# Will this change to a Trainium2 kernel pass its check?

The kernel runs 3 model parts in a row (pe, gru, lumina) on the 8 cores of one Trainium2 chip. It is written with Tile and Bass and kept as a source tree under src/, which a build step joins into one file. The check builds it, runs it in the instruction-level simulator with the race detector on, and compares the outputs with a reference. The source before the change passes.

## The change

~~~diff
--- a/src/lumina/attention.py
+++ b/src/lumina/attention.py
@@ -6,7 +6,6 @@
     nc, sb = k.nc, k.sb
     maxima, rows, probs, done = {}, {}, {}, {}
     turns[2].hold(k.pe)
-    k.pe.after(k.act, v)
     for h in range(HEADS):
         ps = sb.bank(BANKS_MAX[h])
         for t in range(TILES):
@@ -24,6 +23,7 @@
             inst = nc.tensor.matmul(ps[:, t * TOKENS : (t + 1) * TOKENS], lhsT=sb.l_ka[:, h, t * P : (t + 1) * P], rhs=sb.l_qa[:, h], start=True, stop=True)
         k.act.after(k.pe, k.pe.mark(inst))
         probs[h] = k.act.mark(nc.scalar.activation(out=sb.l_PT[:, h].rearrange("p t n -> p (t n)"), in_=ps, func=ACT.Exp, scale=SCALE))
+    k.pe.after(k.act, v)
     row(0)
     row(1)
     score(0)
--- a/src/lumina/enter.py
+++ b/src/lumina/enter.py
@@ -43,7 +43,7 @@
     return angles.spread(k, [(sb.l_angn[:, i], out[:, :].rearrange("p (c s b) -> p s c b", s=2, b=16)) for i, out in enumerate((sb.l_cosT, sb.l_sinT))])
 def blank_rows(k):
     k.pool.after(k.pool, k.pool.n)
-    k.pool.mark(k.nc.gpsimd.memset(k.sb.l_mix[64:128, 1], 0.0))
+    return k.pool.mark(k.nc.gpsimd.memset(k.sb.l_mix[64:128, 1], 0.0))
 def blank(k):
     nc, sb = k.nc, k.sb
     k.pool.after(k.pe, k.down_done)
--- a/src/lumina/plan.py
+++ b/src/lumina/plan.py
@@ -67,12 +67,4 @@
     ("l_y", V0 + 29696, (P, 12, 32), BF, "l_down", "end"),
     ("l_yn", V0 + 30464, (32, 1536), BF, "l_down", "end"),
 )
-AFTER_TRUNK = ("l_recv", "l_h2all", "l_rsall", "l_u", "l_bgu", "l_PT", "l_lnr", "l_rl", "l_m2", "l_send", "l_x2", "l_x2b", "l_c", "l_sq2", "l_rstd", "l_h2", "l_hid", "l_sg", "l_y", "l_yn", "g_yT")
-def trunk_use(rows):
-    return [row[0] for row in rows if row[0] not in AFTER_TRUNK]
-HEADS_USE = ("k_mats", "k_minus", "v_cols", "pe_x2", "pe_y0", "g_hT", "g_w_o", "g_b_o", "g_yT", "l_qa", "l_ka", "l_va", "l_m2", "l_PT", "l_lnr", "l_rl", "l_mix", "l_w_o", "l_send", "l_recv")
-END_USE = (
-    "k_mats", "k_eps", "v_cols", "w_dn_last", "pe_hid", "pe_x2", "pe_y0", "pe_y0n", "g_yT", "g_y1", "l_mod", "l_g2", "l_recv", "l_x2", "l_xT", "l_x2b", "l_c",
-    "l_sq2", "l_rstd", "l_h2", "l_h2all", "l_rsall", "l_w_gate", "l_w_up", "l_w_down", "l_sh2", "l_bgu", "l_u", "l_sg", "l_hid", "l_send", "l_y", "l_yn",
-)
 
--- a/src/schedule.py
+++ b/src/schedule.py
@@ -5,7 +5,7 @@
 from src.common.warm import warm
 from src.gru import layer as gru
 from src.gru.output import rows as rows_of
-from src.lumina import enter, fold, plan, project
+from src.lumina import enter, fold, project
 from src.lumina import layer as lumina
 from src.lumina import mlp as mlp_of_lumina
 from src.pe import layer as pe
@@ -17,7 +17,7 @@
     sb = k.sb
     y0, y0_last, y1 = Rows(k, "y0", 10, 768), Rows(k, "y0_last", 10, 256), Rows(k, "y1", 6, 768)
     y2 = [Rows(k, "y2a", 2, 768), Rows(k, "y2b", 2, 768)]
-    with passage(k, "trunk", plan.trunk_use(sb.rows), (), (y0, y1)):
+    with passage(k, "all", [row[0] for row in sb.rows], (y0, y1), (y0_last, *y2)):
         y, entry, angles = pe.run(k)
         angles.spread(k)
         ones, folded, y0_rows = enter.blank(k), fold.Fold(k), mlp.RowsOf(k, y, banks.of("rows0"))
@@ -37,29 +37,25 @@
         seventh.some(20)
         k.pe.after(k.act, narrow)
         project.seed(k, folded, (1,))
-        enter.blank_rows(k)
+        blanked = enter.blank_rows(k)
         k.x.arrived(k.pool, "nall")
         wide_rows, narrow_rows = (0, sb.pe_y0n[:, 0, 0:768], (k.act, wide)), (8, sb.pe_y0n[0:32, 1, 0:768], (k.act, narrow))
         k.x.to_first([y0.pieces(k, wide_rows, narrow_rows), y1.pieces(k, (4, sb.g_y1[0:32, 1], (k.act, last)))])
-        for out in (y0, y1):
-            out.sent(k)
         turns, v = project.run(k, folded, angles.mark, ones, seventh.some)
-    early = gru.Early(k, g)
-    with passage(k, "heads", plan.HEADS_USE):
+        early, shifted = gru.Early(k, g), []
+        k.pe.after(k.pool, blanked)
         lumina.weigh_heads(k, turns, v, early, lambda: mlp.output_chunk(k, y, 7, seventh.ps, seventh.mark))
-    shifted = []
-    sixth = mlp.LateChunk(k, 6, banks.of("down_late"), [(k.dve, k.dve.n)])
-    def send_early():
-        free = (k.act, k.act.n), (k.dve, k.dve.n)
-        mark = early.rows()
-        shifted.append(mlp_of_lumina.shift_columns(k, free))
-        sixth.some(16)
-        k.x.arrived(k.pool, "att1")
-        k.x.to_first([y1.pieces(k, (0, sb.g_y1[0:64, 0], mark))])
-    def send_rows(part, rows, *ready):
-        k.x.to_first([y2[part].pieces(k, (0, rows, *ready))])
-        y2[part].sent(k)
-    with passage(k, "end", plan.END_USE, (y0, y1), (y0_last, *y2)):
+        sixth = mlp.LateChunk(k, 6, banks.of("down_late"), [(k.dve, k.dve.n)])
+        def send_early():
+            free = (k.act, k.act.n), (k.dve, k.dve.n)
+            mark = early.rows()
+            shifted.append(mlp_of_lumina.shift_columns(k, free))
+            sixth.some(16)
+            k.x.arrived(k.pool, "att1")
+            k.x.to_first([y1.pieces(k, (0, sb.g_y1[0:64, 0], mark))])
+        def send_rows(part, rows, *ready):
+            k.x.to_first([y2[part].pieces(k, (0, rows, *ready))])
+            y2[part].sent(k)
         x2 = lumina.middle(k, x, send_early, sixth.some)
         mlp.output_chunk(k, y, 6, sixth.ps, sixth.mark)
         wide, narrow = mlp.late_rows(k, y, banks.of("rows0_late"))
~~~

## Review

The change merges the passages trunk, heads and end of src/schedule.py into one passage named all, and moves one wait in attention.py. What does src/schedule.py read in full before the change, and which calls surround each passage?

~~~text
$ cat -n src/schedule.py | sed -n '1,80p'
1	from concourse import mybir
2	from src.common import banks, tables
3	from src.common.results import Rows
4	from src.common.sections import passage
5	from src.common.warm import warm
6	from src.gru import layer as gru
7	from src.gru.output import rows as rows_of
8	from src.lumina import enter, fold, plan, project
9	from src.lumina import layer as lumina
10	from src.lumina import mlp as mlp_of_lumina
11	from src.pe import layer as pe
12	from src.pe import mlp
13	def run(k):
14	    with k.tc.manual_schedule(engines={mybir.EngineType.SP}):
15	        stages(k)
16	def stages(k):
17	    sb = k.sb
18	    y0, y0_last, y1 = Rows(k, "y0", 10, 768), Rows(k, "y0_last", 10, 256), Rows(k, "y1", 6, 768)
19	    y2 = [Rows(k, "y2a", 2, 768), Rows(k, "y2b", 2, 768)]
20	    with passage(k, "trunk", plan.trunk_use(sb.rows), (), (y0, y1)):
21	        y, entry, angles = pe.run(k)
22	        angles.spread(k)
23	        ones, folded, y0_rows = enter.blank(k), fold.Fold(k), mlp.RowsOf(k, y, banks.of("rows0"))
24	        weights = lumina.Late(k)
25	        g, late = gru.run(k, entry, weights.beside, folded, angles.make)
26	        x, free = enter.norm_and_send(k, g, late, lambda: y0_rows.turn(range(3)))
27	        weights.behind()
28	        folded.scale()
29	        folded.weights()
30	        last = rows_of(k, sb.l_xT[:, 0:6], (k.dve, x), banks.of("rows1_late"), sb.g_y1[:, 1], k.act)
31	        y0_rows.turn(range(3, 6))
32	        wide, narrow = y0_rows.copy(slice(0, 768))
33	        for line, mark in free:
34	            k.pe.after(line, mark)
35	        project.seed(k, folded, (0,))
36	        seventh = mlp.LateChunk(k, 7, banks.of("down_last"), [(k.act, last)])
37	        seventh.some(20)
38	        k.pe.after(k.act, narrow)
39	        project.seed(k, folded, (1,))
40	        enter.blank_rows(k)
41	        k.x.arrived(k.pool, "nall")
42	        wide_rows, narrow_rows = (0, sb.pe_y0n[:, 0, 0:768], (k.act, wide)), (8, sb.pe_y0n[0:32, 1, 0:768], (k.act, narrow))
43	        k.x.to_first([y0.pieces(k, wide_rows, narrow_rows), y1.pieces(k, (4, sb.g_y1[0:32, 1], (k.act, last)))])
44	        for out in (y0, y1):
45	            out.sent(k)
46	        turns, v = project.run(k, folded, angles.mark, ones, seventh.some)
47	    early = gru.Early(k, g)
48	    with passage(k, "heads", plan.HEADS_USE):
49	        lumina.weigh_heads(k, turns, v, early, lambda: mlp.output_chunk(k, y, 7, seventh.ps, seventh.mark))
50	    shifted = []
51	    sixth = mlp.LateChunk(k, 6, banks.of("down_late"), [(k.dve, k.dve.n)])
52	    def send_early():
53	        free = (k.act, k.act.n), (k.dve, k.dve.n)
54	        mark = early.rows()
55	        shifted.append(mlp_of_lumina.shift_columns(k, free))
56	        sixth.some(16)
57	        k.x.arrived(k.pool, "att1")
58	        k.x.to_first([y1.pieces(k, (0, sb.g_y1[0:64, 0], mark))])
59	    def send_rows(part, rows, *ready):
60	        k.x.to_first([y2[part].pieces(k, (0, rows, *ready))])
61	        y2[part].sent(k)
62	    with passage(k, "end", plan.END_USE, (y0, y1), (y0_last, *y2)):
63	        x2 = lumina.middle(k, x, send_early, sixth.some)
64	        mlp.output_chunk(k, y, 6, sixth.ps, sixth.mark)
65	        wide, narrow = mlp.late_rows(k, y, banks.of("rows0_late"))
66	        warm(k, banks.of("warm_wo2"), 5)
67	        tables.use(k, tables.SILU)
68	        k.x.arrived(k.pool, "h2b")
69	        y0_last.spread(k, (0, sb.pe_y0n[:, 0, 768:1024], (k.act, wide)), (8, sb.pe_y0n[0:32, 1, 768:1024], (k.act, narrow)))
70	        for out in (y0, y1):
71	            out.arrived(k, k.sp)
72	        k.x.arrived(k.sp, "h2b")
73	        mlp_of_lumina.run(k, x2, shifted[0], (k.act, narrow), send_rows)
74	        y0_last.off(k, k.pool)
75	        k.x.departed(k.pool, k.x.so_far())
76	    y0.store(k, k.outs[0], slice(0, 768), (k.nc.sync,) * 2)
77	    y1.store(k, k.outs[1])
78	    with passage(k, "wide", (), (y0_last,)):
79	        y0_last.arrived(k, k.sp)
80	    y0_last.store(k, k.outs[0], slice(768, 1024))
~~~

The listing shows three source passages besides trunk: heads, end and wide. What does passage do with uses, rows and sends?

~~~text
$ cat -n src/common/sections.py | sed -n '1,60p'
1	from contextlib import contextmanager
2	@contextmanager
3	def passage(k, name, uses, rows=(), sends=()):
4	    lines = (k.pe, k.act, k.dve, k.pool) if uses else ()
5	    done = {(r.got, 1): [r.buf[:, :, :]] for r in rows}
6	    if uses:
7	        fin = k.tc.alloc_semaphore(f"fin_{name}")
8	        done[fin, len(lines)] = k.sb.whole(uses)
9	        done |= {(r.out, 1): [r.buf[:, :, :]] for r in sends}
10	    with k.tc.tile_critical(name=name, done=done):
11	        yield
12	        for line in lines:
13	            line.after(line, line.n)
14	            line.e.nop().then_inc(fin, 1)
~~~

The change moves the PE wait on v in weigh_heads from ahead of the maxima to ahead of the rows. What does src/lumina/attention.py order with it?

~~~text
$ cat -n src/lumina/attention.py | sed -n '1,75p'
1	from src.common import banks, softmax
2	from src.common.names import ACT, AXIS, P
3	from src.lumina.config import HEADS, SCALE, TILES, TOKENS
4	BANKS_MAX, BANKS_ROW, BANKS_SCORE, BANKS_OUT = (banks.of(n) for n in ("l_max", "l_row", "l_score", "l_out"))
5	def run(k, turns, v, beside, idle, spare):
6	    nc, sb = k.nc, k.sb
7	    maxima, rows, probs, done = {}, {}, {}, {}
8	    turns[2].hold(k.pe)
9	    k.pe.after(k.act, v)
10	    for h in range(HEADS):
11	        ps = sb.bank(BANKS_MAX[h])
12	        for t in range(TILES):
13	            inst = nc.tensor.matmul(ps[:, t * TOKENS : (t + 1) * TOKENS], lhsT=sb.l_qa[:, h, t * P : (t + 1) * P], rhs=sb.l_ka[:, h], start=True, stop=True)
14	        k.dve.after(k.pe, k.pe.mark(inst))
15	        maxima[h] = k.dve.mark(nc.vector.reduce_max(out=sb.l_m2[:, 2 * h : 2 * h + 2], in_=ps.rearrange("p (t n) -> p t n", t=TILES), axis=AXIS.X))
16	    ring = softmax.Pass(BANKS_ROW)
17	    def row(h):
18	        copier = (k.act, k.act, k.dve)[h]
19	        rows[h] = copier, softmax.max_rows(k, sb.l_m2[:, 2 * h : 2 * h + 2], maxima[h], TILES, ring, sb.l_qa[64:65, h], copier)
20	    def score(h):
21	        ps = sb.bank(BANKS_SCORE[h])
22	        k.pe.after(*rows[h])
23	        for t in range(TILES):
24	            inst = nc.tensor.matmul(ps[:, t * TOKENS : (t + 1) * TOKENS], lhsT=sb.l_ka[:, h, t * P : (t + 1) * P], rhs=sb.l_qa[:, h], start=True, stop=True)
25	        k.act.after(k.pe, k.pe.mark(inst))
26	        probs[h] = k.act.mark(nc.scalar.activation(out=sb.l_PT[:, h].rearrange("p t n -> p (t n)"), in_=ps, func=ACT.Exp, scale=SCALE))
27	    row(0)
28	    row(1)
29	    score(0)
30	    row(2)
31	    spare()
32	    spared = k.dve.n
33	    score(1)
34	    score(2)
35	    for h in range(HEADS):
36	        k.pe.after(k.dve, spared if h == HEADS - 1 else maxima[h])
37	        beside(h)
38	        for t in range(TILES):
39	            done[h] = softmax.value_unit(k, sb.bank(BANKS_OUT[h])[:, 0:TOKENS], sb.l_va[:, t, h], sb.l_PT[:, h, t], probs[h], t == 0, t == TILES - 1)
40	    idle()
41	    mixed = {}
42	    for group in ((0, 1), (2,)):
43	        slot = group[0] // 2
44	        for h in group:
45	            mine, sums = softmax.halves(h == 1)
46	            k.act.after(k.pe, done[h])
47	            inst = softmax.log(k, sb.l_lnr[mine, slot], sb.bank(BANKS_OUT[h])[sums, 0:TOKENS])
48	        k.act.chain(inst)
49	        rows = slice(0, 64 * len(group))
50	        k.dve.after(k.act, k.act.mark(softmax.inverse(k, sb.l_rl[rows, slot], sb.l_lnr[rows, slot])))
51	        for h in group:
52	            mine = softmax.halves(h == 1)[0]
53	            k.dve.after(k.pe, done[h])
54	            mixed[h] = k.dve.mark(nc.vector.tensor_mul(sb.l_mix[mine, h // 2], sb.bank(BANKS_OUT[h])[mine, 0:TOKENS], sb.l_rl[mine, slot]))
55	    return mixed
~~~

PSUM banks are picked by name. Which names share a bank with l_max, l_row, l_score, l_out and down_late?

~~~text
$ cat -n src/common/banks.py | sed -n '1,75p'
1	from src.common.stages import STAGES
2	ROWS = (
3	    ("tile", (0, 1), "start", "qkv", ()),
4	    ("q", (2,), "start", "qkv", ()),
5	    ("k", (3,), "start", "qkv", ()),
6	    ("pair", (4, 5), "start", "qkv", ()),
7	    ("v", (6,), "start", "qkv", ()),
8	    ("spare", (7,), "start", "qkv", ()),
9	    ("max", (0, 1, 2), "att", "att", ()),
10	    ("max_first", (1, 2, 3, 4), "att", "att", ("max",)),
11	    ("score", (3, 4, 5), "att", "att", ("max_first",)),
12	    ("out", (6, 7), "att", "att", ()),
13	    ("own", (1, 2), "att", "att", ("max", "max_first")),
14	    ("wo0", (0,), "att", "att", ("max",)),
15	    ("norm0", (1, 2), "att", "att", ("max", "max_first", "own")),
16	    ("wo1", (0,), "wo", "wo", ()),
17	    ("norm1", (1, 2), "wo", "wo", ()),
18	    ("up0", (3, 4, 0, 1), "wo", "up", ("wo1", "norm1")),
19	    ("wo2", (5,), "wo", "wo", ()),
20	    ("norm2", (6, 7), "wo", "wo", ()),
21	    ("up", (2, 5, 6, 7), "up", "up", ()),
22	    ("down", (0, 1, 2, 3), "down", "down", ()),
23	    ("rows0", (4, 7), "gru_out", "gru_out", ()),
24	    ("gate_rx", (0, 1), "gru", "gru", ()),
25	    ("gate_z", (2, 3), "gru", "gru", ()),
26	    ("gate_h", (4,), "gru", "gru", ()),
27	    ("state", (5, 6), "down", "gru", ()),
28	    ("warm_gru", (7,), "gru", "gru", ()),
29	    ("shift", (7, 3), "gru", "gru", ("gate_z", "warm_gru")),
30	    ("angles", (1,), "gru", "gru", ("gate_rx",)),
31	    ("late", (1, 3), "gru", "gru_out", ("gate_rx", "gate_z", "shift", "angles")),
32	    ("norm_x", (0, 2), "gru_out", "l_in", ()),
33	    ("rows1_late", (5,), "gru_out", "l_in", ()),
34	    ("down_last", (5,), "l_in", "l_qkv", ("rows1_late",)),
35	    ("warm_in", (3,), "l_in", "l_in", ()),
36	    ("pack", (0, 1, 2), "l_qkv", "l_qkv", ()),
37	    ("mean", (3, 4), "l_qkv", "l_qkv", ()),
38	    ("l_v", (6, 7), "l_qkv", "l_qkv", ()),
39	    ("l_score", (0, 1, 2), "l_att", "l_att", ()),
40	    ("l_max", (3, 4, 6), "l_att", "l_att", ()),
41	    ("l_out", (3, 4, 5), "l_att", "l_att", ("l_max",)),
42	    ("l_row", (7, 2), "l_att", "l_att", ("l_score",)),
43	    ("warm_att", (7,), "l_att", "l_att", ("l_row",)),
44	    ("early", (7,), "l_att", "l_att", ("l_row", "warm_att")),
45	    ("part", (0, 1, 2, 6), "l_wo", "l_wo", ()),
46	    ("sum", (7, 0), "l_wo", "l_wo", ("part",)),
47	    ("rows1_early", (2,), "l_wo", "l_wo", ("part",)),
48	    ("l_norm", (3, 4), "l_wo", "l_wo", ()),
49	    ("down_late", (5,), "l_wo", "l_wo", ()),
50	    ("shift2", (6,), "l_wo", "l_wo", ("part",)),
51	    ("warm_wo2", (6,), "l_wo", "l_wo", ("part", "shift2")),
52	    ("rows0_late", (7,), "l_wo", "l_wo", ("sum",)),
53	    ("gate", (0, 2, 3, 5), "l_ff", "l_ff", ()),
54	    ("gated", (1, 6, 4, 7), "l_ff", "l_ff", ()),
55	    ("part2", (0, 1, 2, 6), "l_down", "l_down", ()),
56	    ("sum2", (3, 4), "l_down", "l_down", ()),
57	    ("rows2", (5, 7, 0, 1), "l_down", "l_down", ("part2",)),
58	)
59	def checked(rows):
60	    stage, table = STAGES.index, {}
61	    for i, (name, banks, first, last, _) in enumerate(rows):
62	        for other, others, a, b, _ in rows[:i]:
63	            meet = stage(first) <= stage(b) and stage(a) <= stage(last) and set(banks) & set(others)
64	            assert not meet or other in rows[i][4], (other, name)
65	        table[name] = banks
66	    return table
67	TABLE = checked(ROWS)
68	def of(name):
69	    banks = TABLE[name]
70	    return banks[0] if len(banks) == 1 else banks
~~~

The value v and the turns come from project.run. On which engine and at which instruction is v marked?

~~~text
$ cat -n src/lumina/project.py | sed -n '1,80p'
1	from src.common import banks, consts, norm, rope, vectors
2	from src.common.names import ACT, ALU, P
3	from src.lumina.config import EPS, TOKENS, XC
4	BANKS, BANKS_MEAN, BANKS_V = banks.of("pack"), banks.of("mean"), banks.of("l_v")
5	def packs(k):
6	    sb, low, high = k.sb, slice(0, 64), slice(64, 128)
7	    return (
8	        ("lumina_gq", [(low, sb.l_qa[0:64, 0], k.act), (high, sb.l_qa[0:64, 1], k.act)]),
9	        ("lumina_gqk", [(low, sb.l_qa[0:64, 2], k.act), (high, sb.l_ka[0:64, 0], k.act)]),
10	        ("lumina_gk", [(low, sb.l_ka[0:64, 1], k.act), (high, sb.l_ka[0:64, 2], k.dve)]),
11	    )
12	def seed(k, fold, tiles):
13	    for i in range(3) if 0 in tiles else ():
14	        fold.seed(k.sb.bank(BANKS[i])[:, 0:TOKENS], i * P, P, True)
15	    for t in tiles:
16	        fold.seed(k.sb.bank(BANKS_V[t])[:, 0:192], 384, 192, False)
17	def product(k, i, fold):
18	    nc, sb = k.nc, k.sb
19	    ps = sb.bank(BANKS[i])[:, 0:TOKENS]
20	    for c in range(XC):
21	        k.pe.after(k.dve, fold.folded[0, c])
22	        inst = nc.tensor.matmul(ps, lhsT=sb.l_w_qkv[:, c, i * P : (i + 1) * P], rhs=sb.l_nall[:, :, c], start=False, stop=(c == XC - 1), skip_group_check=True)
23	    raw = k.pe.mark(inst)
24	    k.act.after(k.pe, raw)
25	    return raw, k.act.mark(nc.scalar.activation(out=sb.l_sq[:, i], in_=ps, func=ACT.Square))
26	def head_norm(k, i, raw, square, gain):
27	    nc, sb = k.nc, k.sb
28	    ms = sb.bank(BANKS_MEAN[i % 2])[:, 0:TOKENS]
29	    k.pe.after(k.act, square)
30	    mean = k.pe.mark(nc.tensor.matmul(ms, lhsT=sb.k_head[:, :], rhs=sb.l_sq[:, i], start=True, stop=True))
31	    m = norm.root(k, BANKS_MEAN[i % 2], TOKENS, mean, 1, consts.eps(k, EPS), sb.l_ln[:, i], sb.l_rs[:, i])
32	    k.dve.after(k.pe, raw)
33	    k.dve.after(k.act, m)
34	    return k.dve.mark(nc.vector.scalar_tensor_tensor(out=sb.l_qg[:, i], in0=sb.bank(BANKS[i])[:, 0:TOKENS], scalar=vectors.col(k, gain), in1=sb.l_rs[:, i], op0=ALU.mult, op1=ALU.mult))
35	def values(k, fold, t):
36	    nc, sb = k.nc, k.sb
37	    ps = sb.bank(BANKS_V[t])[:, 0:192]
38	    for c in range(XC):
39	        k.pe.after(k.dve, fold.folded[1, c])
40	        for i in range(4):
41	            rows = ps[32 * i : 32 * i + 32]
42	            inst = nc.tensor.matmul(rows, lhsT=sb.l_nall[:, 4 * t + i, c], rhs=sb.l_w_qkv[:, c, 384:576], start=False, stop=(c == XC - 1), skip_group_check=True)
43	    return k.pe.mark(inst)
44	def keep_values(k, t, mark):
45	    nc, sb = k.nc, k.sb
46	    ps = sb.bank(BANKS_V[t])[:, 0:192]
47	    k.act.after(k.pe, mark)
48	    for head in range(3):
49	        at = 64 * (head % 2)
50	        inst = nc.scalar.copy(sb.l_va[:, t, head, at : at + 64], ps[:, 64 * head : 64 * head + 64])
51	    return k.act.mark(inst)
52	def turn(k, i, mark):
53	    return rope.add(k, mark, BANKS[i], TOKENS, k.sb.l_t1[:, i], k.sb.l_t2[:, i], packs(k)[i][1])
54	def angled(k, i, normed):
55	    sb = k.sb
56	    return rope.products(k, sb.l_qg[:, i], (k.dve, normed), sb.l_cosT[:, :], sb.l_sinT[:, :], sb.l_t1[:, i], sb.l_t2[:, i], None)
57	def run(k, fold, tables, ones, fill):
58	    gains = [gain for gain, _ in packs(k)]
59	    k.dve.after(k.act, tables)
60	    k.act.after(k.pool, ones)
61	    k.x.arrived(k.pe, "nall")
62	    raws, squares, marks, turns = {}, {}, {}, {}
63	    for i in range(2):
64	        raws[i], squares[i] = product(k, i, fold)
65	    marks[0] = angled(k, 0, head_norm(k, 0, raws[0], squares[0], gains[0]))
66	    raws[2], squares[2] = product(k, 2, fold)
67	    marks[1] = angled(k, 1, head_norm(k, 1, raws[1], squares[1], gains[1]))
68	    v0 = values(k, fold, 0)
69	    marks[2] = angled(k, 2, head_norm(k, 2, raws[2], squares[2], gains[2]))
70	    v1 = values(k, fold, 1)
71	    turns[0] = turn(k, 0, marks[0])
72	    turns[1] = turn(k, 1, marks[1])
73	    keep_values(k, 0, v0)
74	    fill(6)
75	    turns[2] = turn(k, 2, marks[2])
76	    fill(6)
77	    return turns, keep_values(k, 1, v1)
~~~

weigh_heads and middle run in the passages that merge. What does each do first?

~~~text
$ cat -n src/lumina/layer.py | sed -n '1,80p'
1	from src.lumina import attention, enter, load, output
2	def prefetch_early(k):
3	    for key, out, in_ in load.output_weights(k):
4	        k.stream.push(key, out, in_, [(k.pe, k.up_done[7])])
5	class Late:
6	    def __init__(self, k):
7	        self.k, self.free, self.loads = k, [(k.pe, k.down_done)], load.mlp_weights(k)
8	    def beside(self):
9	        for key, pieces in self.loads[:2]:
10	            self.k.stream.pieces(key, pieces, self.free, 4)
11	    def behind(self):
12	        self.k.x.off(self.k.sp, "nall")
13	        for key, pieces in self.loads[2:]:
14	            self.k.stream.pieces(key, pieces, self.free, 4)
15	class Angles:
16	    def __init__(self, k):
17	        self.batch, self.mark = enter.load_angles(k), None
18	    def spread(self, k):
19	        self.turn = enter.spread_angles(k, self.batch)
20	    def make(self):
21	        self.mark = self.turn()
22	def weigh_heads(k, turns, v, early, spare):
23	    mixed = attention.run(k, turns, v, early.seed, early.make, spare)
24	    early.keep()
25	    output.partials(k, mixed)
26	def middle(k, x, idle, fill):
27	    return output.finish(k, x, idle, fill)
~~~

The middle stage calls output.finish. Which waits stand in front of its first reads and sends, and is l_mix on Pool waited for?

~~~text
$ cat -n src/lumina/output.py | sed -n '1,80p'
1	from src.common import banks, consts, norm
2	from src.common.names import P
3	from src.common.warm import warm
4	from src.lumina import mod, reduce
5	from src.lumina.config import EPS, GATE_A, KC, OWN, PARTS, TOKENS, WIDTH
6	BANKS, BANKS_SUM, BANKS_NORM, BANK_SPARE = (banks.of(n) for n in ("part", "sum", "l_norm", "warm_wo2"))
7	def partials(k, mixed):
8	    nc, sb = k.nc, k.sb
9	    spreads, banks_of = [], lambda m: sb.bank(BANKS[m % 4])[:, 0:TOKENS]
10	    for i in range(2):
11	        k.stream.wait(k.pe, f"l_w_o{i}")
12	    def product(m, chunk):
13	        if m >= 4 and chunk == 0:
14	            k.pe.after(*spreads[m - 4])
15	        for h in ((0, 1), (2,))[chunk]:
16	            k.pe.after(k.dve, mixed[h])
17	        w = sb.l_w_o[:, chunk, m * P : (m + 1) * P]
18	        return nc.tensor.matmul(banks_of(m), lhsT=w, rhs=sb.l_mix[:, chunk], start=chunk == 0, stop=chunk == 1)
19	    for m in range(4):
20	        product(m, 0)
21	    for m in range(KC):
22	        if m >= 4:
23	            product(m, 0)
24	        mark = k.pe.mark(product(m, 1))
25	        spreads.append(reduce.spread(k, m, banks_of(m), mark))
26	        reduce.send(k, "att", spreads, "nall")
27	def finish(k, x_mark, idle, fill):
28	    nc, sb = k.nc, k.sb
29	    idle()
30	    parts = []
31	    k.dve.after(k.dve, x_mark)
32	    for part, chunks in enumerate(PARTS):
33	        x2 = sb.l_x2[:, chunks]
34	        reduce.gated(k, "att", part, BANKS_SUM[part], GATE_A, x2)
35	        rounded = k.dve.mark(nc.vector.tensor_add(sb.l_x2b[:, chunks], x2, sb.l_xT[:, chunks]))
36	        x2_mark = k.dve.mark(nc.vector.tensor_add(x2, x2, sb.l_xT[:, chunks]))
37	        parts += [(sb.l_x2b[:, m], k.dve, rounded) for m in range(chunks.start, chunks.stop)]
38	    total = norm.sums(k, parts, BANKS_NORM[0], OWN)
39	    def gather(part, mark):
40	        chunks = PARTS[part]
41	        k.pool.after(k.dve, mark)
42	        k.x.gather(f"h2{'ab'[part]}", sb.l_h2all[:, :, chunks].rearrange("p r c t -> p r (c t)"), sb.l_h2[:, chunks].rearrange("p c t -> p (c t)"), (k.pool, "att1"))
43	    steps = norm.split_norm(
44	        k, x2_mark, sb.l_x2[:, :, :], total, sb.l_c[:, :, :], sb.l_sq2[:, :, :], sb.l_rstd[:, 1], sb.l_rstd[:, 0], KC, OWN, WIDTH,
45	        consts.eps(k, EPS), BANKS_NORM, sb.l_h2[:, :, :], sb.l_g2[:, :], PARTS, gather,
46	    )
47	    next(steps)
48	    warm(k, BANK_SPARE, 3)
49	    k.pool.after(k.act, norm.finish(steps))
50	    k.x.gather("root", sb.l_rsall[:, :, :], sb.l_rstd[:, 0])
51	    fill()
52	    return x2_mark
~~~

gru.Early is now built inside the merged passage. What does it set up, and what do keep and rows wait for?

~~~text
$ cat -n src/gru/layer.py | sed -n '1,80p'
1	from src.common import banks, tables
2	from src.common.lines import Batch
3	from src.common.warm import warm
4	from src.gru import load, output, state, steps
5	def prefetch(k, between):
6	    up, first = k.up_done, load.input_weights(k)
7	    between = [(key, [(out, in_)]) for key, out, in_ in between]
8	    for items, mark in ((first[:3], k.wo_done), (first[3:], up[0]), (load.recurrent_weights(k), up[3]), (between, up[7]), (load.output_weights(k), up[7])):
9	        for key, parts in items:
10	            k.stream.pieces(key, parts, [(k.pe, mark), (k.pool, k.x2_moved), (k.dve, k.x2_read)])
11	def small_loads(k, free):
12	    batch = Batch(k.tc, "gru_small")
13	    for line, mark in free:
14	        k.pool.after(line, mark)
15	    load.small(k, batch)
16	    return batch
17	class Entry:
18	    def __init__(self, k, small):
19	        self.k, self.g, self.small, self.blank = k, steps.Steps(), small, state.blank(k)
20	    def chunk(self, c, mark):
21	        if c == 0:
22	            state.first(self.k, self.g, self.small, self.blank)
23	        self.last = mark
24	def run(k, entry, start, fold, angles):
25	    g, late = entry.g, output.Output(k, 2, 1, banks.of("late"))
26	    def seed():
27	        k.pe.after(k.act, fold.rows)
28	        warm(k, banks.of("warm_gru"), 2)
29	        late.seed()
30	    def beside(parts):
31	        return lambda: [part() for part in parts]
32	    fills = {3: (fold.scale, fold.scale), 4: (fold.scale, fold.scale), 5: (fold.scale, fold.keep_shift)}
33	    steps.run(k, g, entry.last, {0: start, 4: beside((angles, fold.shift)), 5: seed}, fills)
34	    tables.use(k, tables.ATTENTION)
35	    return g, late
36	class Early:
37	    def __init__(self, k, g):
38	        self.k, self.g, self.part = k, g, output.Output(k, 0, 2, (banks.of("early"),))
39	    def seed(self, i):
40	        self.part.seed((i,))
41	    def make(self):
42	        self.made = self.part.add(self.g, 0)
43	    def keep(self):
44	        k = self.k
45	        k.act.after(k.pe, self.made)
46	        self.kept = k.act.mark(k.nc.scalar.copy(k.sb.g_yT[:, :, :], self.part.banks[0]))
47	    def rows(self):
48	        k = self.k
49	        return k.act, output.rows(k, k.sb.g_yT[:, :, :], (k.act, self.kept), banks.of("rows1_early"), k.sb.g_y1[:, 0], k.act)
~~~

The partials call reduce.spread and reduce.send. Which engine reads each part bank, in which order, and what does send make Pool wait for?

~~~text
$ grep -rnE . src/lumina/reduce.py
1:from src.common.names import P
2:from src.lumina import mod
3:from src.lumina.config import OWN, PARTS
4:def count(part):
5:    return PARTS[part].stop - PARTS[part].start
6:def spread(k, m, ps, mark):
7:    dst, src = k.sb.l_send[:, :, m], ps.rearrange("p (s t) -> p s t", t=OWN)
8:    line, copy = ((k.act, k.nc.scalar.copy), (k.dve, k.nc.vector.tensor_copy))[m % 2]
9:    line.after(k.pe, mark)
10:    k.x.departed(line, k.send_free)
11:    return line, line.mark(copy(dst, src))
12:def send(k, key, spreads, behind):
13:    for i, chunks in enumerate(PARTS):
14:        if len(spreads) == chunks.stop:
15:            for line, mark in spreads[-2:]:
16:                k.pool.after(line, mark)
17:            dst = k.sb.l_recv[:, :, :].rearrange("p r (m t) -> p r m t", t=OWN)[:, :, chunks].rearrange("p r m t -> p r (m t)")
18:            k.x.scatter(f"{key}{i}", dst, k.sb.l_send[:, :, chunks].rearrange("p s m t -> p s (m t)"), (k.pool, behind))
19:def total(k, key, part, bank):
20:    cols, n = slice(PARTS[part].start * OWN, PARTS[part].stop * OWN), count(part) * OWN
21:    ps = k.sb.bank(bank)[:, 0:n]
22:    k.x.arrived(k.pe, f"{key}{part}")
23:    for r in range(8):
24:        inst = k.nc.tensor.matmul(ps, lhsT=k.sb.k_ident[:, :], rhs=k.sb.l_recv[:, r, cols], start=(r == 0), stop=(r == 7))
25:    return ps.rearrange("p (m t) -> p m t", t=OWN), k.pe.mark(inst)
26:def gated(k, key, part, bank, which, out):
27:    sums, mark = total(k, key, part, bank)
28:    gate = mod.vector(k, which, PARTS[part].start, count(part)).unsqueeze(2).broadcast_to([P, count(part), OWN])
29:    k.dve.after(k.pe, mark)
30:    return k.dve.chain(k.nc.vector.tensor_mul(out, sums, gate))
~~~

Banks rows1_early and part both use bank 2, and send_early calls early.rows before it passes free on; of the spreads, PE waits in the printed partials only for those of m-4. What does output.rows in src/gru/output.py wait for before its transposes into bank 2?

~~~text
$ cat -n src/gru/output.py | sed -n '36,43p'
36	def rows(k, x, mark, bank, out, line):
37	    n = x.shape[2]
38	    ps = k.sb.bank_bf(bank)[0:n, 0 : KC * P]
39	    k.pe.after(*mark)
40	    for m in range(KC):
41	        inst = k.nc.tensor.transpose(ps[:, m * P : (m + 1) * P], x[:, m], k.sb.k_ident[:, :])
42	    line.after(k.pe, k.pe.mark(inst))
43	    return line.mark((k.nc.scalar.copy if line is k.act else k.nc.vector.tensor_copy)(out[0:n], ps))
~~~

The values that bound the loop over m in partials and the sends by PARTS are not yet seen. What are KC, PARTS, OWN and TOKENS, which fix the last spread on bank 2?

~~~text
$ grep -rnE = src/lumina/config.py
2:TOKENS, WIDTH, HIDDEN = 256, 1536, 4096
3:KC, XC = WIDTH // P, 6
4:HEADS = 3
5:TILES = TOKENS // P
6:OWN = 32
7:HC = HIDDEN // 8 // P
8:EPS = 1e-6
9:SCALE = 0.125
10:GRU_WIDTH = 768
11:PARTS = (slice(0, 6), slice(6, 12))
12:SHIFT_A, GAIN_A, GATE_A, SHIFT_M, GAIN_M, GATE_M = range(6)
~~~

In lines 36 to 43 the only PE wait is for the passed mark, which early.rows sets to kept, and KC is 12, so m=10 is the last product on bank 2. Which pages of docs/ say what done orders at the next section, and what the build refuses?

~~~text
$ grep -rnE 'done=|done\b.*(section|critical|semaphore)|tile_critical.*(refus|reject|rais|wait)' docs
(library or docs, not printed)
~~~

Tile adds no waits between the instructions of a section body; a tensor that the context writes and done leaves out keeps the drains in place. A rule refusing the longer list was not shown. The decisive hazard is bank 2 between reduce.spread for m=10 and the transposes of early.rows. Does the check on the changed kernel report that race?

## Verdict

1. The change joins trunk, heads and end into one section, moves the wait on v, and adds a PE wait on the Pool memset of l_mix.
2. Before, trunk, heads and end each ended with self-waits and fin increments, with whole PSUM listed; the entry to end likely ordered later bank accesses after them. Between the instructions of one body Tile adds no waits.
3. Moved wait: l_max uses banks 3, 4, 6. keep_values(0) reads bank 6 on ACT before turn 2, which PE holds on. keep_values(1) reads bank 7, first rewritten by row(0), after the wait. Likely closed.
4. l_mix: PE waits for blanked before attention. Pool marks the memset before its nall wait. Closed.
5. down_late on bank 5: LateChunk takes the DVE count after the mixed products. Likely closed.
6. Bank 2 is open. part is (0, 1, 2, 6), so m=10 uses bank 2 and reduce.spread copies it on ACT. product waits for spreads[m-4], so PE's last ACT wait there is spreads[6]; in partials, Pool alone waits for spreads[10] and [11]. Then send_early computes free but calls early.rows first. Before its transposes into bank 2 (rows1_early), output.rows waits only for kept, marked before all spreads. Free is passed on only later, to shift_columns. Nothing orders ACT's read before PE's write: it fires.
7. Still open: section rules for the longer done list and unused out semaphores. Neither outweighs step 6.

Forecast: data race.

## The check

~~~text
tile_stack_pe_gru_lumina.py: 47 modules, 2420 lines
E   concourse.bass_interp.WorkerRaceCondition: Worker process crashed during simulation: 1 (exit code 1), 2 (exit code 1), 3 (exit code 1), 4 (exit code 1), 5 (exit code 1), 6 (exit code 1), 7 (exit code 1), 8 (exit code 1)
E   Worker 1 raised bass_rust.PsumBankConflict: PSUM bank conflict (core 0): Activation READ(psum_banks) and the earlier PE WRITE(psum_banks) both use PSUM bank 2, partitions 0-31, and nothing orders them: the earlier instruction is PE instruction #2648 and engine Activation is only synchronized with PE instructions through #2645. Two engines may not access one 2048-byte PSUM bank within the same 32-partition quadrant at the same time, reads included and whether or not their bytes overlap (here partitions 0-63 on PE and 0-127 on Activation): the bank is one single-ported RAM per partition and the hardware does not arbitrate. On trn2 the NEFF runs to completion and NRT reports TRAINIUM_NC_ERROR_TYPE_PSUM_COLLISION (NRT_EXEC_COMPLETED_WITH_ERR, code 1004), a colliding read can return corrupted data and a colliding Activation or DVE write is mostly dropped; measured for every pairing of a PE write, an Activation read or write and a DVE read or write in one block, clean across quadrants and across banks. Order the two with a semaphore wait, or put them on different banks. (neuron-cc's sc
E   Prior Instruction I-5312 :  PE Matmult out=[dt.bfloat16@psum_banks_set+2048:[[8192, 64], [1, 128]]] in=[dt.bfloat16@timed_kernel/k_mats_94_set:[[512, 128], [1, 128]], dt.bfloat16@timed_kernel/g_yT_174_set:[[384, 128], [1, 64]]] start_tensor_calc=True stop_tensor_calc=True is_transpose=True tile_size=(128, 64) tile_position=(0, 0)  layer=timed_kernel
E   Current Instruction I-5303 : ACT TensorCopy wait:S[line_pe]>=330 out=[dt.bfloat16@timed_kernel/l_send_222_set+320:[[3072, 128], [384, 8], [1, 32]]] in=[dt.float32@psum_banks_set+1024:[[4096, 128], [1, 256]]]  update:S[line_act]++1 layer=timed_kernel
E   Prior WRITE AP: PhysicalAccessPattern(ap=[[8192, 64], [1, 128]], offset=2048, dtype=dt.bfloat16, dynamic_ap_info=None, memref='psum_banks', memsetref='psum_banks_set', shape_register=None, bass_ap=None)
E   Current READ AP: PhysicalAccessPattern(ap=[[4096, 128], [1, 256]], offset=1024, dtype=dt.float32, dynamic_ap_info=None, memref='psum_banks', memsetref='psum_banks_set', shape_register=None, bass_ap=None)
E   Prior Instruction Traceback:
E     File "test_sim_stack_pe_gru_lumina.py", line 1161, in test_tile_stack_pe_gru_lumina
E       _rtest()
E     File "test_sim_stack_pe_gru_lumina.py", line 867, in test_tile_stack_pe_gru_lumina
E       _ret = tile_stack_pe_gru_lumina_kernel(tc, ins, outs)
E     File "src/main.py:35, in tile_stack_pe_gru_lumina_kernel
E       schedule__run(k)
E     File "src/schedule.py:15, in schedule__run
E       schedule__stages(k)
E     File "src/schedule.py:59, in schedule__stages
E       x2 = lumina_layer__middle(k, x, send_early, sixth.some)
E     File "src/lumina/layer.py:27, in lumina_layer__middle
E       return lumina_output__finish(k, x, idle, fill)
E     File "src/lumina/output.py:29, in lumina_output__finish
E       idle()
E     File "src/schedule.py:51, in send_early
E       mark = early.rows()
E     File "src/gru/layer.py:49, in rows
E       return k.act, gru_output__rows(k, k.sb.g_yT[:, :, :], (k.act, self.kept), common_banks__of("rows1_early"), k.sb.g_y1[:, 0], k.act)
E     File "src/gru/output.py:41, in gru_output__rows
E       inst = k.nc.tensor.transpose(ps[:, m * common_names__P : (m + 1) * common_names__P], x[:, m], k.sb.k_ident[:, :])
E   Current Instruction Traceback:
E     File "test_sim_stack_pe_gru_lumina.py", line 1161, in test_tile_stack_pe_gru_lumina
E       _rtest()
E     File "test_sim_stack_pe_gru_lumina.py", line 867, in test_tile_stack_pe_gru_lumina
E       _ret = tile_stack_pe_gru_lumina_kernel(tc, ins, outs)
E     File "src/main.py:35, in tile_stack_pe_gru_lumina_kernel
E       schedule__run(k)
E     File "src/schedule.py:15, in schedule__run
E       schedule__stages(k)
E     File "src/schedule.py:47, in schedule__stages
E       lumina_layer__weigh_heads(k, turns, v, early, lambda: pe_mlp__output_chunk(k, y, 7, seventh.ps, seventh.mark))
E     File "src/lumina/layer.py:25, in lumina_layer__weigh_heads
E       lumina_output__partials(k, mixed)
...
E       spreads.append(lumina_reduce__spread(k, m, banks_of(m), mark))
E     File "src/lumina/reduce.py:11, in lumina_reduce__spread
E       return line, line.mark(copy(dst, src))
E   (The other workers' errors are in this exception's `raised`, and on stderr.)
1 failed
~~~

## Finding the cause

The check confirmed the race: it names PE Matmult I-5312 from src/gru/output.py line 41 and ACT TensorCopy I-5303 from src/lumina/reduce.py line 11 on bank 2. The question is whether a PE wait on the newest ACT mark ahead of early.rows in send_early is enough for the check, or whether a further lost order shows.

The message names PSUM bank 2: the ACT copy of reduce.spread (src/lumina/reduce.py line 11) reads it, and the PE transpose of output.rows (src/gru/output.py line 41) writes it, with nothing ordering them. Banks part and rows1_early share bank 2, and m=10 is its last product (10 % 4 = 2), copied by ACT since 10 is even. PE waits for spreads[m-4], so its highest ACT wait among the spreads is spreads[6]. Before its transposes, early.rows waits only for kept, which ACT marks before the spreads. The pair free, taken before early.rows, reaches PE only later, in shift_columns. The change removed the boundary between the passages heads and end, which ordered these accesses. Its joining of them into the passage all in src/schedule.py set the failure off.

~~~diff
--- a/src/schedule.py
+++ b/src/schedule.py
@@ -48,6 +48,7 @@
         sixth = mlp.LateChunk(k, 6, banks.of("down_late"), [(k.dve, k.dve.n)])
         def send_early():
             free = (k.act, k.act.n), (k.dve, k.dve.n)
+            k.pe.after(*free[0])
             mark = early.rows()
             shifted.append(mlp_of_lumina.shift_columns(k, free))
             sixth.some(16)
~~~

PE now waits for the ACT copy of m=10 before the transposes, so the conflict on bank 2 should disappear. The kernel likely passes; a second access that only a removed boundary ordered, in SBUF or in another bank, remains the main risk.

~~~text
tile_stack_pe_gru_lumina.py: 47 modules, 2421 lines
Relative error of output 0 in the simulator: 2.944e-03
Relative error of output 1 in the simulator: 4.072e-03
Relative error of output 2 in the simulator: 4.547e-03
1 passed
~~~

## Why

With the passages heads and end of src/schedule.py joined, nothing ordered two accesses to PSUM bank 2, which src/common/banks.py gives to both part and rows1_early. The ACT copy in reduce.spread reads the product m=10 there, and the PE transposes of output.rows write there after a wait for kept, a mark that ACT makes before the spreads. The changed kernel failed with PsumBankConflict on these two accesses. With k.pe.after(*free[0]) ahead of early.rows, the check passed. The runs do not isolate which part of the removed boundary had ordered the pair.

To carry away: in these runs, the transposes of early.rows into bank 2 held where a passage boundary or a PE wait on the newest ACT mark stood between them and the last spreads, and failed where neither did.

Read before the verdict: src/schedule.py:1-80, src/common/sections.py:1-60, src/lumina/attention.py:1-75, src/common/banks.py:1-75, src/lumina/project.py:1-80, src/lumina/layer.py:1-80, src/lumina/output.py:1-80, src/gru/layer.py:1-80, src/gru/output.py:36-43.
